# Will this change to a Trainium2 kernel pass its check?

The kernel runs 3 model parts in a row (retnet, hunyuan, clip) on the 8 cores of one Trainium2 chip. It is written with Tile and Bass and kept as a source tree under src/, which a build step joins into one file. The check builds it, runs it in the instruction-level simulator with the race detector on, and compares the outputs with a reference. The source before the change passes.

## The change

~~~diff
--- a/src/common/memory.py
+++ b/src/common/memory.py
@@ -93,8 +93,8 @@
         "sum_ps": "7",
     },
     "hunyuan": {
-        "cond": "5", "mod": "602", "heads": "7", "tp": "012", "qk": "34", "vv": "56", "tq": "7", "first_max": "012350123501",
-        "s": "017", "st": "24", "pv": "6", "memT": "01", "kv": "45", "kT": "6", "vectors": "6",
+        "cond": "5", "mod": "603", "heads": "7", "tp": "012", "qk": "34", "vv": "56", "tq": "7", "first_max": "013501351701",
+        "s": "017010101017017017", "st": "24", "pv": "6", "memT": "62", "kT": "6", "vectors": "6",
         "own": "12", "mixT": "3", "acc": "012", "cq": "01", "css": "2", "cs": "34730147", "ctp": "5", "cpv": "6", "m2T": "2",
         "co": "017", "mean": "3", "gate": "56", "var": "4", "bup": "7", "up": "012345", "x2": "67", "dn": "012345",
     },
--- a/src/hunyuan/cross.py
+++ b/src/hunyuan/cross.py
@@ -7,25 +7,28 @@
 from src.hunyuan.qkv import rms_of
 @scoped
 def text_turn(L, g):
-    nc = L.nc
+    L.memp[g] = tp = L.bank("memT", [128, 4, 256], BF)
+    for kk in range(4):
+        turn(L.nc, tp[:, kk, :].rearrange("p (i c) -> p i c", i=2), [L.memx[:, i, 4 * g + kk::8] for i in range(2)], L.ident)
+def text_copy(L, g):
     if g == 0:
         L.memT = L.tile("memT", [128, 8, M_TXT], BF)
-    tp = L.bank("memT", [128, 4, 256], BF)
-    for kk in range(4):
-        turn(nc, tp[:, kk, :].rearrange("p (i c) -> p i c", i=2), [L.memx[:, i, 4 * g + kk::8] for i in range(2)], L.ident)
-    (nc.vector.tensor_copy if g else nc.scalar.copy)(L.memT[:, 4 * g:4 * g + 4, :], tp[:])
+    L.nc.scalar.copy(L.memT[:, 4 * g:4 * g + 4, :], L.memp[g][:])
 @scoped
-def text_kv(L, i):
+def text_kv(L, i, half):
     nc = L.nc
-    kv = L.bank("kv", [128, 2, SL])
-    for kt in range(8):
+    if half == 0:
+        L.kv = L.bank("s", [128, 2, SL])
+    for kt in range(4 * half, 4 * half + 4):
         lhs = L.memT[:, kt, 128 * i:128 * i + 128]
-        accumulate(nc, [(kv[:, j, :], lhs, w[:, kt, :], j == 0 and kt == 0, kt == 7) for j, w in enumerate(L.wckv)])
-    z = L.scratch("z", [128, 4, E])
-    bias = L.bckv[:].rearrange("p (a e) -> p a e", e=E)
-    nc.vector.tensor_tensor(z[:], kv[:].rearrange("p a (h e) -> p (a h) e", e=E), bias, ALU.add)
-    nc.vector.tensor_copy(L.vc[:, i, :, 0:E], z[:, 2:4, :])
-    L.kz[i] = z
+        accumulate(nc, [(L.kv[:, j, :], lhs, w[:, kt, :], j == 0 and kt == 0, kt == 7) for j, w in enumerate(L.wckv)])
+    if half:
+        L.kz[i] = L.scratch("z", [128, 4, E])
+        nc.scalar.copy(L.kz[i][:], L.kv[:].rearrange("p a (h e) -> p (a h) e", e=E))
+def text_bias(L, i):
+    z, bias = L.kz[i], L.bckv[:].rearrange("p (a e) -> p a e", e=E)
+    L.nc.vector.tensor_tensor(L.vc[:, i, :, 0:E], z[:, 2:4, :], bias[:, 2:4, :], ALU.add)
+    L.nc.vector.tensor_tensor(z[:, 0:2, :], z[:, 0:2, :], bias[:, 0:2, :], ALU.add)
 @scoped
 def text_norm(L, i):
     k, kn = L.kz[i][:, 0:2, :], L.scratch("zn", [128, 4, E], BF)[:, 0:2, :]
--- a/src/hunyuan/layer.py
+++ b/src/hunyuan/layer.py
@@ -7,13 +7,13 @@
 from src.hunyuan.config import D, E, H, HALF, HT, KT, M_TXT, NT, OWN, RUN, SL
 from src.hunyuan.cross import (
     add_b_co, alloc_cross, co_part, cq_group, cq_norm, cross_scores, cross_turn, cross_values, text_gain, text_kv,
-    text_norm, text_share, text_turn, turn_mix2,
+    text_bias, text_copy, text_norm, text_share, text_turn, turn_mix2,
 )
 from src.hunyuan.ffn import (
     COLUMNS, HALVES, alloc_ffn, centre, deviation, down_columns, down_finish, down_matmul, gate_rows, hand_rows, own_gate,
     move_gate, parts_sent, prepare_up, residual_rows, send_part, split_gate, up_first, up_second,
 )
-from src.hunyuan.loads import load_attention, load_co, load_cross, load_down, load_ffn
+from src.hunyuan.loads import load_attention, load_co, load_down, load_ffn
 from src.hunyuan.mod import finish_mod, part_mod2, share_mod2, share_mod345
 from src.hunyuan.oproj import o_group, residual_base, turn_mix
 from src.hunyuan.plan import ORDER_ATTENTION, ORDER_CROSS, ORDER_HEADS, ORDER_OUTPUT
@@ -26,8 +26,8 @@
     "m": qk_norm, "k": qk_turn, "h": turn_head_vectors,
     "own": lambda L: own_tokens(L), "part": lambda L, _: part_mod2(L), "mod": lambda L, i=345: share_mod2(L) if i == 2 else share_mod345(L), "e": first_max,
     "E": exp_scores, "V": weigh_values, "M": score_max, "R": max_row, "X": share_mix,
-    "w": lambda L, bank, n: L.warm_pe(bank, n), "memT": text_turn,
-    "kv": text_kv, "kn": text_norm, "vec": turn_vectors, "f": finish_mod, "base": residual_base, "mix": turn_mix,
+    "w": lambda L, bank, n: L.warm_pe(bank, n), "memT": text_turn, "memC": text_copy,
+    "kv": text_kv, "kz": text_bias, "kn": text_norm, "vec": turn_vectors, "f": finish_mod, "base": residual_base, "mix": turn_mix,
     "gain": text_gain, "share": text_share,
     "o": lambda L, i: o_group(L, 4 * i),
     "cq": cq_group, "bco": add_b_co, "cn": cq_norm, "cs": cross_scores, "cT": cross_turn, "cv": cross_values,
@@ -64,7 +64,6 @@
     with nc.named_scope("self_attention"):
         run_words(L, ORDER_ATTENTION, STEPS)
 def output(L):
-    load_cross(L)
     L.nc.scalar.preload_act_table_set("natural_log_exp_and_others")
     L.xpT = L.tile("xpT", [128, KT, OWN])
     L.x1T = L.tile("x1T", [128, KT, OWN])
--- a/src/hunyuan/loads.py
+++ b/src/hunyuan/loads.py
@@ -66,11 +66,9 @@
 def load_attention(L):
     L.wo = square(L, "w_o", *3 * (L.areas["w_o_a"],), *3 * (L.areas["w_o_b"],), inner=KT)
     L.wcq = square(L, "w_cq", *6 * (L.areas["w_cq"],))
+    L.wm345, mod = plan_wmod(L, "mod345_", 33 * 128, 33 * 128, L.areas["w_mod345"], pieces=3)
     o, cq = L.wo.loads("w_o"), L.wcq.loads("w_cq")
-    L.stream.later(o[:3] + cq[:3] + o[3:] + cq[3:])
-def load_cross(L):
-    L.wm345, mod = plan_wmod(L, "mod345_", 33 * 128, 33 * 128, L.areas["w_mod345"], pieces=3)
-    L.stream.later(mod, seen=L.mixg[1])
+    L.stream.later(o[:3] + cq[:3] + o[3:] + cq[3:] + mod)
 def load_co(L):
     L.wco = square(L, "w_co", *3 * (L.areas["w_co_a"],), *3 * (L.areas["w_co_b"],))
     L.stream.later(L.wco.loads("w_co"), seen=L.Vall)
--- a/src/hunyuan/plan.py
+++ b/src/hunyuan/plan.py
@@ -1,14 +1,14 @@
 ORDER_HEADS = """
 t01 D s2 a2 q0 Y4 s3 z0 n0 a3 q1 Y5 stores t23 z1 n1 h q2 k0 s4 part2 mod2 z2 n2 a4 q3 t4 k1 s5 z3 a5 q4 k2 n3 open z4 t5 n4
-q5 z5 k3 v5 n5 b5 own e000 e001 k4 m5 e002 e100 k5 e101 e010 e011 e012 memT0
+q5 z5 k3 v5 n5 b5 own e000 e001 k4 m5 e002 e100 memT0 memT1 k5 memC0 e101 e010 e011 e012 memC1
 """
 ORDER_ATTENTION = """
-R0 e102 e110 E00 e111 e112 E01 M200 R1 E02 M201 M202 E10 M210 M211 V00 E11 M212 E12 V01 V02 R2 M300 M301 E20 M302 V10 M310
-E21 M311 V11 M312 E22 V12 X0 R3 memT1 V20 E30 V21 E31 V22 E32 V30 V31 V32 X1
+R0 e102 e110 E00 e111 e112 E01 M200 kv00 R1 E02 M201 M202 E10 M210 M211 kv01 V00 E11 M212 E12 V01 V02 R2 M300 M301 E20 M302
+V10 M310 E21 M311 V11 M312 kv10 E22 V12 X0 R3 kz0 kn0 V20 E30 kv11 V21 E31 V22 E32 kz1 kn1 V30 V31 V32 X1
 """
-ORDER_OUTPUT = "kv0 kn0 kv1 kn1 vec f21 base mix0 gain share wco mix1 o0 o1 o2"
+ORDER_OUTPUT = "gain share vec f21 base w73 mod w73 mix0 wco w72 mix1 o0 o1 o2"
 ORDER_CROSS = """
-cq0 bco cq1 cn0 cq2 cn1 cs0 cq3 cn2 cs1 cT0 load cs2 mod cv0 cn3 cT1 cs3 w32 cv1 cT2 w22 mT0 cv2 cT3
+cq0 bco cq1 cn0 cq2 cn1 cs0 cq3 cn2 cs1 cT0 load cs2 w22 cv0 cn3 cT1 cs3 w32 cv1 cT2 w22 mT0 cv2 cT3
 co0 cv3 mT1 co1 mT2 f33 sg w41 co2
 """
 
--- a/src/hunyuan/qkv.py
+++ b/src/hunyuan/qkv.py
@@ -100,5 +100,5 @@
     nc.gpsimd.memset(L.V[:, :, :, E:E + 1], 1.0)
 def alloc_qkv_phase(L):
     L.hT = L.tile("hT", [128, KT, T], BF)
-    L.st, L.xn, L.acc, L.vv, L.z, L.rms, L.qn, L.kn, L.kz = ({} for _ in range(9))
+    L.st, L.xn, L.acc, L.vv, L.z, L.rms, L.qn, L.kn, L.kz, L.memp = ({} for _ in range(10))
 
--- a/src/retnet/layer.py
+++ b/src/retnet/layer.py
@@ -17,7 +17,7 @@
     "g": g_proj, "rope": rope, "V": evac_v, "G": evac_g, "s": scores, "fade": fade_scores, "pv": values,
     "ln": norm_stats, "gate": norm_gate, "M": chain(turn_mix, share_mix), "T": turn_mix, "m": share_mix,
     "o": out_proj, "r": residual, "O": chain(out_proj, residual), "X": send_x1,
-    "U": chain(second_rms, up_proj, gelu), "t": turn_hid, "D": down_proj, "Y": chain(add_parts, hand_rows),
+    "N": second_rms, "U": chain(up_proj, gelu), "t": turn_hid, "D": down_proj, "Y": chain(add_parts, hand_rows),
 }
 def start(program, ins, out):
     L = Layer(program, ins, out)
--- a/src/retnet/plan.py
+++ b/src/retnet/plan.py
@@ -13,6 +13,6 @@
 qk5 gate4 M4 rope5 O0 v5 V5 X0 O1 s5 fade5 g5 G5 X1
 """
 ORDER_LAST_MIX = "pv5 ln5 o2 gate5 r2 T5"
-FFN_FIRST, FFN_SECOND, FFN_THIRD = "O3 X2 U0 X3", "O4 t0 U1 X4 O5", "t1 U2 D1 t2 Y0 U3 D2 t3 Y1"
-FFN_LAST = ("U4", "D3 t4 Y2"), ("U5", "D4 t5 Y3")
+FFN_FIRST, FFN_SECOND, FFN_THIRD = "O3 X2 N0 U0 X3", ("O4 t0 N1 U1", "X4 O5"), "t1 N2 U2 D1 t2 N3 Y0 U3 D2 t3 N4 Y1"
+FFN_LAST = ("U4", "D3 t4 N5 Y2"), ("U5", "D4 t5 Y3")
 
--- a/src/schedule.py
+++ b/src/schedule.py
@@ -34,8 +34,10 @@
     retnet.open_ffn(r, [h.m01], ["m01"])
     retnet.feed_forward(r, FFN_FIRST)
     hunyuan_loads.prefetch_qkv(h, [r.x1r[b] for b in (2, 3, 3)])
-    retnet.feed_forward(r, FFN_SECOND)
-    silu_cond(h)
+    for i, order in enumerate(FFN_SECOND):
+        retnet.feed_forward(r, order)
+        if i == 0:
+            silu_cond(h)
     retnet.open_rows(r, *hunyuan.early_exchanges(h))
     h.rows_block = r.rows_block
     alloc_heads(h)
~~~

## Review

The diff retargets PSUM banks for hunyuan in src/common/memory.py: "kv" disappears, "memT" becomes "62", "s" becomes an eighteen-digit string, and L.kv now takes its bank from "s". This read, from that hunk, asks where the areas such as w_mod345 are placed.

~~~text
$ cat -n src/common/memory.py | sed -n '1,80p'
1	END = 212832
2	AREAS = {"fixed": (0, 512)}
3	def place(layer, on, **sizes):
4	    at = AREAS[on][0] if isinstance(on, str) else on
5	    for name, size in sizes.items():
6	        AREAS[name if "." in name else f"{layer}.{name}"] = at, size
7	        at += size
8	place("retnet", 512, keep=20960)
9	place("retnet", 21504, w_o=16384, w_up=16384, landing=49152, small=2112, sends=5728, xts=24672, proj=56320, cycle=8192, attn=12288)
10	place("retnet", "retnet.landing", own_rows=1344, ga8=704, xown=22528, xr=16384, cs=3072, gap=3072, zero=1024, squares=1024)
11	place("retnet", "retnet.landing", part=24576, rows=24576)
12	place("retnet", "retnet.xts", xT=12288, xall=12384)
13	place("retnet", "retnet.xts", w_down=12288)
14	place("retnet", "retnet.proj", **{"hunyuan.w_mod01": 11264}, x1=4096)
15	place("retnet", 160512, recv=24576, tail=24704)
16	place("retnet", "retnet.sends", y=3072)
17	place("hunyuan", "retnet.keep", w_o_a=16896, own=4096)
18	place("hunyuan", "retnet.w_o", heads=8288, w_ck=2976, memx=4096, m2=512, hT=16896)
19	place("hunyuan", "retnet.w_o", gathered=16896, part=5632)
20	place("hunyuan", "hunyuan.part", w_o_b=14080, spare=1792)
21	place("hunyuan", "hunyuan.w_mod01", xn=11264)
22	place("hunyuan", "retnet.rows", x=24576)
23	place("hunyuan", "retnet.xall", w_qkv=11616)
24	place("hunyuan", "retnet.small", work=24640, middle=16896, text=13824, kept_a=32800, kept_b=18464, vectors=2784)
25	place("hunyuan", "hunyuan.work", lead=8288, pt=13824, mix=2112)
26	place("hunyuan", "retnet.w_down", w_mod2=8288)
27	place("hunyuan", "hunyuan.work", cross=24640)
28	place("hunyuan", "hunyuan.work", t4=2816, gap_t4=4352, xb=10688, u3=4608)
29	place("hunyuan", "hunyuan.text", gap_xn=2240, memT=4096, w_cv=3392, early=1920, m01=1024)
30	place("hunyuan", "hunyuan.text", second1=5184, second2=5888, gap_tok=640, x2tok=2112)
31	place("hunyuan", "retnet.landing", w_cq=30976, w_co_a=16896)
32	place("hunyuan", "hunyuan.middle", w_co_b=14080)
33	place("hunyuan", "hunyuan.w_o_a", w_up=16896)
34	place("hunyuan", "hunyuan.middle", w_mod345=16896)
35	place("hunyuan", "hunyuan.w_cq", w_down=16896, gate=5632, hid=9216, recv=16896)
36	place("hunyuan", "hunyuan.gate", part_b=5632)
37	place("hunyuan", 8192, part_c=5632, gsl2=704)
38	place("clip", "hunyuan.own", tokens_a=2816, **{"hunyuan.o_a": 1280})
39	place("clip", "hunyuan.recv", xn=5120)
40	place("clip", "hunyuan.w_up", late=15744, **{"hunyuan.o_b": 1152})
41	place("clip", "hunyuan.gathered", h0=6400, hid=6400, x=3200)
42	place("clip", "hunyuan.part", hm=6400, mix=2048, own=5120, temp=512)
43	place("clip", "hunyuan.spare", cols=1792)
44	place("clip", "hunyuan.w_down", w_up=25600, w_down=25600, gap_t4=768, smask=10240, probs=11008, other=7680)
45	place("clip", 135168, w_o_first=7680, pt=4096, recv=9600)
46	place("clip", "clip.recv", xn_a=2560)
47	place("clip", "clip.w_o_first", y=7680)
48	place("clip", "clip.tokens_a", ln=2816)
49	place("clip", "hunyuan.kept_a", w_qkv=20480, masks=2560, rows=960, tokens_bc=7680, yall=15360, ha=6400)
50	place("clip", "clip.tokens_bc", w_o=7680)
51	STAGES = {
52	    "retnet start": """
53	        fixed r.keep r.w_o r.w_up r.own_rows r.ga8 r.xown r.xr r.cs r.gap r.zero r.squares r.xT r.xall r.proj r.cycle r.attn""",
54	    "retnet attention": "fixed r.keep r.w_o r.w_up r.landing r.small r.sends r.w_down r.xall r.proj r.cycle r.attn",
55	    "retnet ffn": """
56	        fixed r.keep r.w_o r.w_up r.landing r.small r.sends r.w_down r.x1 r.recv r.tail
57	        h.w_mod01 h.w_qkv h.w_cv h.early h.m01 h.vectors""",
58	    "retnet rows": """
59	        fixed r.keep r.part r.rows r.small r.y r.w_down r.x1 r.recv r.tail
60	        h.m01 h.xn h.w_qkv h.heads h.w_ck h.memx h.m2 h.w_cv h.hT h.early h.vectors""",
61	    "hunyuan heads": """
62	        fixed h.hT h.own h.heads h.w_ck h.memx h.m2 h.m01 h.xn h.x h.w_qkv h.memT h.early h.w_mod2 h.w_cv h.kept_a h.kept_b h.vectors""",
63	    "hunyuan attention": """
64	        fixed h.w_o_a h.own h.heads h.w_ck h.memx h.m2 h.m01 h.w_o_b h.pt h.mix h.w_co_b h.memT h.w_cv h.kept_a h.kept_b h.vectors""",
65	    "hunyuan cross": "fixed h.w_o_a h.w_o_b h.w_cq h.w_co_a h.w_co_b h.cross h.second1 h.second2 h.x2tok h.kept_a h.kept_b h.vectors h.gathered",
66	    "hunyuan up": """
67	        fixed h.w_up h.gathered h.part h.w_down h.gate h.hid h.recv h.t4 h.xb h.u3 h.second2 h.x2tok h.kept_b h.vectors
68	        h.o_a c.xn_a
69	        c.tokens_a c.w_qkv c.masks c.rows c.tokens_bc c.cols c.other c.w_o_first""",
70	    "hunyuan down": """
71	        fixed h.part_c h.gsl2 h.o_a h.o_b h.part h.w_down h.part_b h.hid h.recv h.t4 h.x2tok h.kept_b h.vectors
72	        c.h0 c.hid c.x c.mix c.own c.temp c.smask c.probs c.pt c.xn_a
73	        c.tokens_a c.w_qkv c.masks c.rows c.tokens_bc c.cols c.other c.w_o_first""",
74	    "clip start": """
75	        fixed h.o_a h.o_b c.xn c.tokens_a c.h0 c.hid c.x c.hm c.mix c.own c.cols c.other c.w_o_first c.w_qkv c.masks c.rows
76	        c.tokens_bc c.yall c.ha""",
77	    "clip": """
78	        fixed h.o_a h.o_b c.late c.ln c.h0 c.hid c.x c.hm c.mix c.own c.cols c.w_up c.w_down c.other c.smask c.pt c.probs
79	        c.y c.recv c.temp c.w_qkv c.masks c.rows c.w_o c.yall c.ha""",
80	}
~~~

Lines 1 to 80 show areas, not banks: h.middle begins after h.work in retnet.small (line 24), and w_co_b (line 32) and w_mod345 (line 34) both start there. First hazards: w_mod345 sharing bytes with w_co_b, w_qkv (line 23) or xn (line 21). This read of the diff's load file asks what orders those loads.

~~~text
$ cat -n src/hunyuan/loads.py | sed -n '1,80p'
1	from src.common.names import BF
2	from src.common.order import known_at_end
3	from src.common.stream import Load
4	from src.common.weights import Tiled, as_rows, on_every, row_of, standing
5	from src.hunyuan.config import D, D_TXT, E, KT, SL
6	def early_vectors(L):
7	    ins = L.ins
8	    L.cond = L.tile("cond", [1, SL], BF)
9	    L.b01 = L.tile("b01", [128, 2, KT], BF)
10	    L.bqkv = L.tile("bqkv", [128, 3 * SL], BF)
11	    L.hrows = L.tile("hrows", [20, E], BF)
12	    spread = [on_every(L.bqkv[:, i * SL:(i + 1) * SL], ins[n]) for i, n in enumerate(("b_q", "b_k", "b_v"))]
13	    heads = [(L.hrows[i:i + 1, :], row_of(ins[n])) for i, n in enumerate(("g_qn", "g_kn", "g_cqn", "g_ckn"))]
14	    heads.append((L.hrows[4:20, :], ins["b_cq"].rearrange("(h e) -> h e", e=E)))
15	    b01 = [(L.b01[:, i, :], ins["b_mod"][i * D:(i + 1) * D].rearrange("(p t) -> p t", t=KT)) for i in range(2)]
16	    return [
17	        Load("cond", [(L.cond[:], ins["cond"][:, :])], [L.cond[:]]),
18	        Load("b01", b01, [L.b01[:]]),
19	        Load("bqkv", spread, [L.bqkv[:]]),
20	        Load("bqkv", heads, [L.hrows[:]]),
21	    ]
22	def plan_wmod(L, key, c0, n, area, pieces=1):
23	    m = n // pieces
24	    src, out, plan, late = L.ins["w_mod"], [], [], []
25	    for i in range(pieces):
26	        wa, wb = (area.tile(n, [rows, m], BF) for n, rows in (("wma", 128), ("wmb", 48)))
27	        cols = slice(c0 + i * m, c0 + i * m + m)
28	        plan.append(Load(f"{key}{i}", [(wa[:], src[0:128, cols])], [wa[:]]))
29	        late.append(Load(f"{key}b", [(wb[:], src[128:176, cols])], [wb[:]]))
30	        out.append((wa, wb))
31	    return out, plan + late
32	def plan_mod01(L):
33	    L.wm01, plan = plan_wmod(L, "mod01_", 0, 22 * 128, L.areas["w_mod01"], pieces=2)
34	    return plan
35	def prefetch(L, arrived):
36	    cond, *vectors = early_vectors(L)
37	    L.stream.load("hunyuan", [cond, *plan_mod01(L), *vectors], seen=arrived)
38	def prefetch_qkv(L, arrivals):
39	    L.wqkv = [Tiled(L.ins[n], standing("wqkv", L.areas["w_qkv"]), inner=KT) for n in ("w_q", "w_k", "w_v")]
40	    known_at_end(L.nc, [*(t for pieces in L.wm01 for t in pieces), L.cond, L.b01, L.bqkv, L.hrows])
41	    for w, arrived in zip(L.wqkv, arrivals):
42	        L.stream.later(w.loads("w_qkv"), seen=arrived)
43	def prefetch_text(L, arrived):
44	    L.memx = L.tile("memx", [128, 2, D_TXT], BF)
45	    L.wckv = [L.tile(n, [128, 8, SL], BF) for n in ("w_ck", "w_cv")]
46	    moves = [(w[:], L.ins[n].rearrange("(p t) n -> p t n", t=8)) for w, n in zip(L.wckv, ("w_ck", "w_cv"))]
47	    moves.append((L.memx[:], L.ins["mem"].rearrange("(t p) n -> p t n", p=128)))
48	    L.stream.later([Load("text", moves), *late_vectors(L, "vectors")], seen=arrived)
49	def late_vectors(L, key):
50	    ins = L.ins
51	    L.vrows = L.tile("vrows", [83, 128], BF)
52	    at, L.vcol, rows = 0, {}, []
53	    for name, lo in (("b_mod", 2 * D), ("b_o", 0), ("b_co", 0), ("b_down", 0), ("b_up", 0)):
54	        n = ins[name].shape[0] // 128 - lo // 128
55	        rows.append(as_rows(L.vrows, at, ins[name][lo:lo + 128 * n]))
56	        L.vcol[name] = at
57	        at += n
58	    L.bckv = L.tile("bckv", [128, 2 * SL], BF)
59	    spread = [on_every(L.bckv[:, i * SL:(i + 1) * SL], ins[n]) for i, n in enumerate(("b_ck", "b_cv"))]
60	    return [Load(key, rows, [L.vrows[:]]), Load(key, spread, [L.bckv[:]])]
61	def load_mod2(L, seen):
62	    L.wm2, plan = plan_wmod(L, "mod2_", 22 * 128, 11 * 128, L.areas["w_mod2"])
63	    L.stream.later(plan, seen=seen)
64	def square(L, name, *areas, inner=1):
65	    return Tiled(L.ins[name], standing(name, *areas), per=2, inner=inner)
66	def load_attention(L):
67	    L.wo = square(L, "w_o", *3 * (L.areas["w_o_a"],), *3 * (L.areas["w_o_b"],), inner=KT)
68	    L.wcq = square(L, "w_cq", *6 * (L.areas["w_cq"],))
69	    o, cq = L.wo.loads("w_o"), L.wcq.loads("w_cq")
70	    L.stream.later(o[:3] + cq[:3] + o[3:] + cq[3:])
71	def load_cross(L):
72	    L.wm345, mod = plan_wmod(L, "mod345_", 33 * 128, 33 * 128, L.areas["w_mod345"], pieces=3)
73	    L.stream.later(mod, seen=L.mixg[1])
74	def load_co(L):
75	    L.wco = square(L, "w_co", *3 * (L.areas["w_co_a"],), *3 * (L.areas["w_co_b"],))
76	    L.stream.later(L.wco.loads("w_co"), seen=L.Vall)
77	def load_ffn(L):
78	    L.wup = Tiled(L.ins["w_up"], standing("w_up", *4 * (L.areas["w_up"],)), per=3)
79	    L.wdn = Tiled(L.ins["w_down"], standing("w_down", *3 * (L.areas["w_down"],)), per=2)
80	    L.stream.later(L.wup.loads("w_up") + L.wdn.loads("w_down")[:2])
~~~

loads.py shows w_mod345 tiles come from area.tile (line 26) and are queued by L.stream.later, formerly with seen=L.mixg[1] (line 73), now without seen. Which waits protect the bytes shared with w_qkv, xn and w_co_b stays open. L.areas is the name to follow: this read of the arena file beside memory.py asks how an area hands out bytes.

~~~text
$ cat -n src/common/arena.py | sed -n '1,75p'
1	from src.common.memory import AREAS, BANKS, END
2	from src.common.names import F32
3	BANK = 2048
4	def size_of(shape, dtype):
5	    size = 4 if dtype == F32 else 2
6	    for n in shape[1:]:
7	        size *= n
8	    return -(-size // 32) * 32
9	class Arena:
10	    def __init__(self, tc, stack):
11	        self.sbuf = stack.enter_context(tc.sbuf_pool(name="arena", bufs=1))
12	        self.psum = stack.enter_context(tc.psum_pool(name="banks", bufs=1))
13	        self.serial = 0
14	    def at(self, name, shape, dtype, offset):
15	        assert offset + size_of(shape, dtype) <= END, name
16	        self.serial += 1
17	        return self.sbuf.tile(shape, dtype, name=f"{name}_{self.serial}", offset=offset)
18	    def bank(self, name, shape, dtype, b):
19	        self.serial += 1
20	        return self.psum.tile(shape, dtype, name=f"{name}_{self.serial}", offset=BANK * b)
21	class Banks:
22	    def __init__(self, arena, layer):
23	        self.arena, self.plan = arena, BANKS[layer]
24	        self.taken = dict.fromkeys(self.plan, 0)
25	    def __call__(self, name, shape, dtype=F32):
26	        k, self.taken[name] = self.taken[name], self.taken[name] + 1
27	        return self.arena.bank(name, shape, dtype, int(self.plan[name][k % len(self.plan[name])]))
28	class GivenBanks(Banks):
29	    given = ()
30	    def __call__(self, name, shape, dtype=F32):
31	        b, *self.given = self.given
32	        assert str(b) in self.plan[name], name
33	        return self.arena.bank(name, shape, dtype, b)
34	class Ring:
35	    def __init__(self, arena, name, first, size, n, shape, dtype):
36	        self.arena, self.name, self.first, self.size, self.n = arena, name, first, size, n
37	        self.shape, self.dtype, self.turn = shape, dtype, 0
38	    def next(self, shape=None, dtype=None):
39	        shape, dtype = shape or self.shape, dtype or self.dtype
40	        assert size_of(shape, dtype) <= self.size, self.name
41	        k, self.turn = self.turn, (self.turn + 1) % self.n
42	        return self.arena.at(self.name, shape, dtype, self.first + k * self.size)
43	class Area:
44	    def __init__(self, arena, name):
45	        self.arena, self.name = arena, name
46	        self.start, self.size = AREAS[name]
47	        self.used, self.rings = 0, {}
48	    def take(self, name, size, at=None):
49	        if at is None:
50	            at, self.used = self.used, self.used + size
51	        assert at + size <= self.size, (self.name, name, at, size, self.size)
52	        return self.start + at
53	    def tile(self, name, shape, dtype, at=None):
54	        return self.arena.at(name, shape, dtype, self.take(name, size_of(shape, dtype), at))
55	    def ring(self, name, shape, dtype, n, at=None, room=None):
56	        size = room or size_of(shape, dtype)
57	        return Ring(self.arena, name, self.take(name, n * size, at), size, n, shape, dtype)
58	    def turn(self, name, shape, dtype, n=2, room=None):
59	        if name not in self.rings:
60	            self.rings[name] = self.ring(name, shape, dtype, n, room=room)
61	        return self.rings[name].next(shape, dtype)
~~~

arena.py lines 18 to 27 show a bank tile placed at 2048*b, b the digit of its name's string at the name's count taken modulo the string's length (line 27), one counter per name, and lines 53 to 54 place area tiles at fixed offsets. So every user of "s", "first_max" and "memT" counts. This read from the diff's steps "e", "E", "V", "M" asks which words take which digits in attention.

~~~text
$ cat -n src/hunyuan/attn.py | sed -n '1,80p'
1	from src.common.matmul import product
2	from src.common.names import ACT, ALU, BF
3	from src.common.order import scoped
4	from src.common.softmax import negated_max, quotient
5	from src.hunyuan.config import E, NT, RUN, SL, T
6	def alloc_attention(L):
7	    L.units = [{"id": (hf, h), "neg": L.scratch("neg", [128, 3, 2])} for hf in range(2) for h in range(2)]
8	def alloc_mix(L):
9	    for hf in range(2):
10	        L.units[2 * hf]["mix"] = L.units[2 * hf + 1]["mix"] = L.scratch("mix", [128, 3, SL], BF)
11	def score_max(L, n, part, i, bank="s"):
12	    nc, u = L.nc, L.units[n]
13	    (hf, h), keys = u["id"], slice(part * T // 2, (part + 1) * T // 2)
14	    s = L.bank(bank, [128, 512])[:, 0:T // 2]
15	    product(nc, s, [(L.qT[:, h, 128 * (3 * hf + i):128 * (3 * hf + i) + 128], L.kT[:, h, keys])])
16	    negated_max(nc, u["neg"][:, i, part:part + 1], s)
17	@scoped
18	def first_max(L, n, part, i):
19	    score_max(L, n, part, i, "first_max")
20	def max_row(L, n):
21	    nc, u = L.nc, L.units[n]
22	    hf, h = u["id"]
23	    row = L.bank("s", [128, 384])
24	    neg = L.scratch("negb", [128, 3], BF)
25	    nc.vector.tensor_tensor(neg[:], u["neg"][:, :, 0], u["neg"][:, :, 1], ALU.min)
26	    for i in range(3):
27	        product(nc, row[96:97, 128 * i:128 * i + 128], [(neg[:, i:i + 1], L.ident[:])])
28	    nc.scalar.copy(L.qT[96:97, h, 384 * hf:384 * hf + 384], row[96:97, :])
29	def exp_scores(L, n, k):
30	    nc, u = L.nc, L.units[n]
31	    hf, h = u["id"]
32	    if k == 0:
33	        u["pt"] = L.scratch("pt", [128, NT, 384], BF)
34	    st = L.bank("st", [128, 2, 512])
35	    for j in range(2):
36	        product(nc, st[:, j, 0:384], [(L.kT[:, h, 128 * (2 * k + j):128 * (2 * k + j) + 128], L.qT[:, h, 384 * hf:384 * hf + 384])])
37	    nc.scalar.activation(u["pt"][:, 2 * k:2 * k + 2, :], st[:, :, 0:384], ACT.Exp)
38	def weigh_values(L, n, i):
39	    nc, u = L.nc, L.units[n]
40	    h = u["id"][1]
41	    if i == 0:
42	        u["pv"] = L.bank("pv", [128, 3, E + 1])
43	    product(nc, u["pv"][:, i, :], [(u["pt"][:, k, 128 * i:128 * i + 128], L.V[:, k, h, :]) for k in range(NT)])
44	    if i == 2:
45	        quotient(nc, u["mix"][:, :, E * h:E * h + E], u["pv"], L.scratch("rec", [128, 3])[:], E)
46	def share_mix(L, hf):
47	    L.block.broadcast(L.mixg[hf][:], L.units[2 * hf]["mix"][:], f"mix{hf}",
48	                      rearrange="R (S j) t f -> S (t j) R f", sizes={"j": RUN, "t": 3})
~~~

Counting the diff's ORDER_ATTENTION with attn.py lines 14, 23 and 34 gives kv00 bank 7 until kv01 and kv10 bank 1 until kv11, no "s" digit reusing either in between, st on banks 2 to 5. Open: scratch "z" and what text_norm writes. This read of cross.py asks for those.

~~~text
$ cat -n src/hunyuan/cross.py | sed -n '1,80p'
1	from src.common.matmul import accumulate, product, turn
2	from src.common.names import ACT, ALU, BF, each
3	from src.common.norm import rsqrt_ln
4	from src.common.order import scoped
5	from src.common.softmax import exp_rows, negated_max, quotient
6	from src.hunyuan.config import D, E, H, HALF, KT, M_TXT, OWN, SL
7	from src.hunyuan.qkv import rms_of
8	@scoped
9	def text_turn(L, g):
10	    nc = L.nc
11	    if g == 0:
12	        L.memT = L.tile("memT", [128, 8, M_TXT], BF)
13	    tp = L.bank("memT", [128, 4, 256], BF)
14	    for kk in range(4):
15	        turn(nc, tp[:, kk, :].rearrange("p (i c) -> p i c", i=2), [L.memx[:, i, 4 * g + kk::8] for i in range(2)], L.ident)
16	    (nc.vector.tensor_copy if g else nc.scalar.copy)(L.memT[:, 4 * g:4 * g + 4, :], tp[:])
17	@scoped
18	def text_kv(L, i):
19	    nc = L.nc
20	    kv = L.bank("kv", [128, 2, SL])
21	    for kt in range(8):
22	        lhs = L.memT[:, kt, 128 * i:128 * i + 128]
23	        accumulate(nc, [(kv[:, j, :], lhs, w[:, kt, :], j == 0 and kt == 0, kt == 7) for j, w in enumerate(L.wckv)])
24	    z = L.scratch("z", [128, 4, E])
25	    bias = L.bckv[:].rearrange("p (a e) -> p a e", e=E)
26	    nc.vector.tensor_tensor(z[:], kv[:].rearrange("p a (h e) -> p (a h) e", e=E), bias, ALU.add)
27	    nc.vector.tensor_copy(L.vc[:, i, :, 0:E], z[:, 2:4, :])
28	    L.kz[i] = z
29	@scoped
30	def text_norm(L, i):
31	    k, kn = L.kz[i][:, 0:2, :], L.scratch("zn", [128, 4, E], BF)[:, 0:2, :]
32	    L.nc.vector.tensor_tensor(kn, k, each(rms_of(L, k), E), ALU.mult)
33	    L.kn[i] = kn
34	@scoped
35	def text_gain(L):
36	    nc = L.nc
37	    tq = L.bank("kT", [128, 2, 2, 128], BF)
38	    turn(nc, tq[:].rearrange("p h i k -> p (h i) k"), [L.kn[i][:, h, :] for h in range(2) for i in range(2)], L.ident)
39	    nc.scalar.activation(L.kc[0:E, :, :].rearrange("p h (i k) -> p h i k", i=2), tq[0:E, :, :, :], ACT.Copy, scale=L.gk[:, 1:2])
40	def text_share(L):
41	    L.block.broadcast(L.Kall[0:E], L.kc[0:E], "k", repeat="R p h k -> S p R h k")
42	    L.block.broadcast(L.Vall[:], L.vc[:], "v", repeat="R p t h e -> S p R t h e")
43	PARTS = (0, 5), (5, 8), (8, KT)
44	def alloc_cross(L):
45	    L.mix2 = L.tile("mix2", [OWN, H, E], BF)
46	    L.mix2T = L.tile("mix2T", [128, KT, OWN], BF)
47	    L.x2b = L.tile("x2b", [128, KT, OWN], BF)
48	    L.csq = L.tile("csq", [128, 2, KT, HALF], BF)
49	    L.rq = L.tile("rq", [OWN, H])
50	    L.cq2, L.cp, L.cpT = {}, {}, {}
51	def add_b_co(L):
52	    b0 = L.vcol["b_co"]
53	    L.nc.vector.tensor_tensor(L.x1T[:], L.x1T[:], each(L.vecT[:, b0:b0 + KT], OWN), ALU.add)
54	@scoped
55	def cq_group(L, g):
56	    nc = L.nc
57	    acc = L.bank("cq", [128, 4, OWN])
58	    split = 8 if g == 0 else KT
59	    slots = []
60	    for k0, k1 in ((0, split), (split, KT)):
61	        for i in range(4):
62	            c0 = E * (4 * g + i)
63	            m = min(128, D - c0)
64	            for kt in range(k0, k1):
65	                slots.append((acc[0:m, i, :], L.wcq.row(kt)[:, c0:c0 + m], L.x1b[:, kt, :], i == 0 and kt == 0, kt == KT - 1))
66	    accumulate(nc, slots)
67	    hs = slice(4 * g, 4 * g + 4)
68	    nc.vector.tensor_tensor(L.qc[0:E, hs, :], acc[0:E, :, :], each(L.headT[:, 4 + 4 * g:8 + 4 * g], OWN), ALU.add)
69	    L.cq2[g] = L.scratch("q2", [E, 4, OWN], BF)
70	    nc.scalar.activation(L.cq2[g][:], L.qc[0:E, hs, :], ACT.Square)
71	@scoped
72	def cq_norm(L, g):
73	    nc = L.nc
74	    hs = slice(4 * g, 4 * g + 4)
75	    ss = L.bank("css", [OWN, 4])
76	    for i in range(4):
77	        product(nc, ss[:, i:i + 1], [(L.cq2[g][:, i, :], L.ones[0:E, 0:1])])
78	    rsqrt_ln(nc, L.rq[:, hs], ss[:], 1.0 / E, L.eps)
79	@scoped
80	def cross_scores(L, g):
~~~

text_norm now runs inside ORDER_ATTENTION, so its output tiles must exist by then. This read of layer.py, the file of the third to fifth hunks, asks where load_attention and alloc_cross are set up relative to the heads, attention, output and cross words.

~~~text
$ cat -n src/hunyuan/layer.py | sed -n '22,101p'
22	)
23	from src.hunyuan.vectors import setup_constants, turn_head_vectors, turn_vectors
24	STEPS = {
25	    "t": turn_tiles, "s": ln_stats, "a": ln_apply, "q": qkv_matmul, "v": v_matmul, "z": qk_bias, "b": v_bias, "n": qk_rms,
26	    "m": qk_norm, "k": qk_turn, "h": turn_head_vectors,
27	    "own": lambda L: own_tokens(L), "part": lambda L, _: part_mod2(L), "mod": lambda L, i=345: share_mod2(L) if i == 2 else share_mod345(L), "e": first_max,
28	    "E": exp_scores, "V": weigh_values, "M": score_max, "R": max_row, "X": share_mix,
29	    "w": lambda L, bank, n: L.warm_pe(bank, n), "memT": text_turn,
30	    "kv": text_kv, "kn": text_norm, "vec": turn_vectors, "f": finish_mod, "base": residual_base, "mix": turn_mix,
31	    "gain": text_gain, "share": text_share,
32	    "o": lambda L, i: o_group(L, 4 * i),
33	    "cq": cq_group, "bco": add_b_co, "cn": cq_norm, "cs": cross_scores, "cT": cross_turn, "cv": cross_values,
34	    "wco": load_co, "load": load_ffn, "sg": split_gate, "mT": turn_mix2, "co": co_part,
35	}
36	def early_exchanges(L):
37	    L.m2 = L.tile("m2", [128, 8, KT])
38	    return [L.m2], ["m2", "m2_read"]
39	def open_first(L):
40	    L.m345 = L.tile("m345", [128, 8, 3 * KT])
41	    L.Kall = L.tile("Kall", [128, 8, 2, M_TXT], BF)
42	    L.Vall = L.tile("Vall", [128, 8, 2, 2, E + 1], BF)
43	    L.mixg = [L.tile(f"mixg{hf}", [HALF, 8, SL], BF) for hf in range(2)]
44	    L.own = L.tile("own", [OWN, D], BF)
45	    landing = [L.m345, L.Kall, L.Vall, *L.mixg, L.own]
46	    L.block = L.first = L.exchange.open(landing, ["m345", "own", "k", "v", "mix0", "mix1"], reads=1, stream="ffn")
47	def own_tokens(L):
48	    own_rows(L.block, L.own[:], L.x, "own", RUN)
49	    L.block.release("own")
50	def prepare(L):
51	    alloc_qkv_phase(L)
52	    setup_constants(L)
53	def heads(L, more):
54	    alloc_attention(L)
55	    run_words(L, ORDER_HEADS, STEPS | more)
56	def attention(L):
57	    nc = L.nc
58	    L.kc = L.tile("kc", [128, 2, M_TXT], BF)
59	    L.vc = L.tile("vc", [128, 2, 2, E + 1], BF)
60	    nc.gpsimd.memset(L.vc[:, :, :, E:E + 1], 1.0)
61	    nc.gpsimd.memset(L.kc[64:128, :, :], 0.0)
62	    alloc_mix(L)
63	    load_attention(L)
64	    with nc.named_scope("self_attention"):
65	        run_words(L, ORDER_ATTENTION, STEPS)
66	def output(L):
67	    load_cross(L)
68	    L.nc.scalar.preload_act_table_set("natural_log_exp_and_others")
69	    L.xpT = L.tile("xpT", [128, KT, OWN])
70	    L.x1T = L.tile("x1T", [128, KT, OWN])
71	    L.x1b = L.tile("x1b", [128, KT, OWN], BF)
72	    L.mixT = L.tile("mixT", [128, KT, OWN], BF)
73	    run_words(L, ORDER_OUTPUT, STEPS)
74	def open_second(L):
75	    L.rstd = L.tile("rstd", [128, OWN])
76	    L.qc = L.tile("qc", [E, H, OWN], BF)
77	    L.cT = L.tile("cT", [128, 2, KT, HALF], BF)
78	    L.x2rows = L.tile("x2rows", [OWN, D], BF)
79	    L.rall = L.tile("rall", [128, 8, OWN])
80	    L.x2tok = L.tile("x2tok", [128, NT, SL], BF)
81	    L.cAll = [L.tile("cAll", [128, 8, KT, HALF], BF) for _ in range(2)]
82	    L.block = L.exchange.open([*L.cAll, L.rall, L.x2tok], numbered(c=3) + ["rall", "x2"])
83	def cross(L):
84	    open_second(L)
85	    L.x2T = L.xpT
86	    alloc_cross(L)
87	    run_words(L, ORDER_CROSS, STEPS)
88	def second_norm(L, open_next):
89	    centre(L)
90	    for i, (k0, k1) in enumerate(((0, 3), (3, KT))):
91	        L.block.broadcast(L.cAll[0][:, :, k0:k1, :], L.cT[:, 0, k0:k1, :], f"c{i}", repeat="R p m t -> S p R m t")
92	    for g in (0, 4, 8):
93	        gate_rows(L, g)
94	    deviation(L)
95	    L.block.broadcast(L.rall[:], L.rstd[:], "rall", repeat="R p t -> S p R t")
96	    L.block.broadcast(L.cAll[1][:], L.cT[:, 1, :, :], "c2", repeat="R p m t -> S p R m t")
97	    load_down(L)
98	    L.second = L.block
99	    open_next()
100	    L.nc.scalar.preload_act_table(ACT.Gelu_apprx_tanh)
101	    alloc_ffn(L)
~~~

kc and vc are allocated in layer.py lines 58 to 59 and the kz words come after, so their existence is closed; load_attention (line 63) now allocates w_mod345 after ORDER_HEADS is emitted. What dropping seen loses is open. This read of the stream file, imported at loads.py line 3, asks that.

~~~text
$ cat -n src/common/stream.py | sed -n '1,70p'
1	from contextlib import contextmanager
2	from dataclasses import dataclass, field
3	from src.common.order import after, seen_by
4	@dataclass
5	class Load:
6	    key: str
7	    moves: list
8	    tiles: list = field(default_factory=list)
9	    lane: str = "bulk"
10	    after: str = ""
11	@dataclass
12	class Gate:
13	    sem: object
14	class Stream:
15	    RING = 30
16	    def __init__(self, tc):
17	        self.tc, self.nc = tc, tc.nc
18	        self.queues = {"bulk": tc.nc.sync, "early": tc.nc.scalar, "own": tc.nc.gpsimd}
19	        self.ring = [tc.alloc_semaphore(f"stream{i}") for i in range(self.RING)]
20	        self.gates = 0
21	        self.sems = {}
22	        self.flight = []
23	    def gate(self):
24	        self.gates += 1
25	        return self.tc.alloc_semaphore(f"gate{self.gates}")
26	    def take(self, keys):
27	        assert len(keys) <= self.RING, keys
28	        taken = dict(zip(keys, self.ring))
29	        self.ring = self.ring[len(keys):] + self.ring[:len(keys)]
30	        return taken
31	    @contextmanager
32	    def section(self, name, plan, done=None):
33	        loads = [x for x in plan if isinstance(x, Load)]
34	        counts = {}
35	        for x in loads:
36	            counts[x.key] = counts.get(x.key, 0) + 16 * len(x.moves)
37	        own = dict.fromkeys(x.key for x in loads if x.lane == "own")
38	        self.sems = self.take([key for key in counts if key not in own])
39	        done = {} if done is None else done
40	        for key, sem in self.sems.items():
41	            done[sem, counts[key]] = [t for x in loads if x.key == key for t in x.tiles]
42	        self.sems |= {key: self.tc.alloc_semaphore(f"own_{key}") for key in own}
43	        with self.nc.named_scope("load_" + name), self.tc.tile_critical(name="load_" + name, done=done):
44	            for item in plan:
45	                if isinstance(item, Gate):
46	                    self.nc.sync.wait_ge(item.sem, 1)
47	                    continue
48	                queue = self.queues[item.lane]
49	                if item.after:
50	                    queue.wait_ge(self.sems[item.after], counts[item.after])
51	                for out, src in item.moves:
52	                    queue.dma_start(out=out, in_=src).then_inc(self.sems[item.key], 16)
53	            yield self.sems
54	    def load(self, name, plan, seen=None):
55	        if seen is not None:
56	            seen_by(self.nc.sync, [seen])
57	        with self.section(name, plan):
58	            pass
59	    def hold(self, engine, key):
60	        with self.tc.tile_critical(name=f"hold_{key}", done={}):
61	            engine.wait_ge(self.sems[key], 16)
62	    def later(self, plan, seen=None, behind=None):
63	        if seen is not None:
64	            seen_by(self.nc.sync, [seen])
65	        for item in plan:
66	            for out, src in item.moves:
67	                dma = self.queues[item.lane].dma_start(out=out, in_=src)
68	                if behind is not None:
69	                    after(self.tc, dma, behind, "loads go between the exchanges")
70	    def paced(self, out, src, depth, due=None):
~~~

Second open matter: word mod moves from ORDER_CROSS, where L.block is the second exchange (layer.py line 82), to ORDER_OUTPUT, and takes PSUM bank 3 instead of 2. This read of mod.py, imported in the diff's layer.py hunk, asks which banks and tiles part_mod2 uses.

~~~text
$ cat -n src/hunyuan/mod.py | sed -n '1,60p'
1	from src.common.matmul import accumulate, product, split
2	from src.common.names import ACT, ALU, AX, BF
3	from src.common.order import scoped
4	from src.hunyuan.config import D, KT, SL
5	COLS = [slice(128 * j, 128 * j + 128) for j in range(KT)]
6	@scoped
7	def silu_cond(L):
8	    nc = L.nc
9	    c = L.bank("cond", [128, 2])
10	    product(nc, c[:, 0:1], [(L.cond[0:1, 0:128], L.ones[0:1, 0:1])])
11	    product(nc, c[0:48, 1:2], [(L.cond[0:1, 128:SL], L.ones[0:1, 0:1])])
12	    t = L.tile("silt", [128, 2])
13	    L.sil = L.tile("sil", [128, 2, 2], BF)
14	    nc.vector.memset(t[:], 0.0)
15	    nc.scalar.activation(t[:, 0:1], c[:, 0:1], ACT.Tanh, scale=0.5)
16	    nc.scalar.activation(t[0:48, 1:2], c[0:48, 1:2], ACT.Tanh, scale=0.5)
17	    nc.vector.tensor_scalar(t[:], t[:], 0.5, 0.5, ALU.mult, ALU.add)
18	    nc.vector.tensor_tensor(t[:, 0:1], t[:, 0:1], c[:, 0:1], ALU.mult)
19	    nc.vector.tensor_tensor(t[0:48, 1:2], t[0:48, 1:2], c[0:48, 1:2], ALU.mult)
20	    split(nc, L.sil, t[:])
21	def natural_log(L):
22	    L.nc.scalar.preload_act_table_set("natural_log_exp_and_others")
23	def mod_matmuls(L, pieces, cols, part, at_once=None):
24	    nc, n = L.nc, len(cols)
25	    ps = L.bank("mod", [128, len(pieces) * n, 2])
26	    for k, rows in ((0, 128), (1, 48)):
27	        slots = [(ps[:, i * n + j, :], w[k][:, c], L.sil[0:rows, k, :], i + j + k == 0, k == 1)
28	                 for i, w in enumerate(pieces) for j, c in enumerate(cols)]
29	        step = at_once if at_once and k == 0 else len(slots)
30	        for at in range(0, len(slots), step):
31	            accumulate(nc, slots[at:at + step])
32	            if step < len(slots):
33	                yield
34	    nc.vector.tensor_reduce(part, ps[:], AX.X, ALU.add)
35	@scoped
36	def mod_matvec(L, pieces, cols, part):
37	    for _ in mod_matmuls(L, pieces, cols, part):
38	        pass
39	def mod_finish(L, every, dst, bias):
40	    nc = L.nc
41	    nc.vector.tensor_reduce(dst, every.rearrange("p r t -> p t r"), AX.X, ALU.add)
42	    nc.vector.tensor_tensor(dst, dst, bias, ALU.add)
43	def mod01_tiles(L):
44	    L.m01 = L.tile("m01", [128, 8, 2 * KT])
45	    L.part01 = L.tile("part01", [128, 2 * KT])
46	    L.mod01 = L.tile("mod01", [128, 2 * KT])
47	def matmuls_mod01(L):
48	    return mod_matmuls(L, L.wm01, [slice(t, D, KT) for t in range(KT)], L.part01[:], at_once=2)
49	def share_mod01(L, block, matmuls):
50	    for _ in matmuls:
51	        pass
52	    block.broadcast(L.m01[:], L.part01[:], "m01", repeat="R p t -> S p R t")
53	def finish_mod01(L):
54	    mod_finish(L, L.m01[:], L.mod01[:], L.b01[:].rearrange("p i t -> p (i t)"))
55	    L.nc.vector.tensor_scalar(L.mod01[:, KT:], L.mod01[:, KT:], 1.0, None, ALU.add)
56	def part_mod2(L):
57	    L.part2 = L.tile("part2", [128, KT])
58	    mod_matvec(L, L.wm2, COLS, L.part2[:])
59	def share_mod2(L):
60	    L.rows_block.broadcast(L.m2[:], L.part2[:], "m2", read="m2_read", repeat="R p t -> S p R t")
~~~

Third open matter: text_copy now runs after k5 while memT tiles hold banks 6 and 2, and kz lives across other scratch words. This read of the qkv file in the diff asks which banks and scratch rings qk_turn, qk_norm, v_bias and rms_of take between memT0 and memC1, and between kz and kn.

~~~text
$ cat -n src/hunyuan/qkv.py | sed -n '28,104p'
28	            turn(nc, tpv[:, kk, :].rearrange("p (i c) -> p i c", i=n), [xh[:, g + kk::KT] for xh in xhs], L.ident)
29	        for kk in range(k):
30	            kt = g + kk
31	            dst = L.hT[:, kt, 128 * t0:128 * (t0 + n)]
32	            sc, sh = L.mod01[:, KT + kt:KT + kt + 1], L.mod01[:, kt:kt + 1]
33	            if act:
34	                nc.scalar.activation(dst, tpv[:, kk, :], ACT.Identity, bias=sh, scale=sc)
35	            else:
36	                nc.vector.tensor_scalar(dst, tpv[:, kk, :], sc, sh, ALU.mult, ALU.add)
37	def lhs(L, tt, kt):
38	    return L.hT[:, kt, 128 * tt:128 * tt + 128]
39	@scoped
40	def qkv_matmul(L, tt):
41	    qk = L.acc[tt] = L.bank("qk", [128, 2, SL])
42	    vv = None if tt == LAST else L.bank("vv", [128, SL])
43	    L.vv[tt] = vv
44	    for kt in range(KT):
45	        for i in range(2):
46	            accumulate(L.nc, [(qk[:, i, :], lhs(L, tt, kt), L.wqkv[i].row(kt), i == 0 and kt == 0, kt == KT - 1)])
47	        if vv is not None:
48	            product(L.nc, vv[:], [(lhs(L, tt, kt), L.wqkv[2].row(kt))], opens=kt == 0, closes=kt == KT - 1)
49	@scoped
50	def v_matmul(L, tt):
51	    L.vv[tt] = L.bank("vv", [128, SL])
52	    product(L.nc, L.vv[tt][:], [(lhs(L, tt, kt), L.wqkv[2].row(kt)) for kt in range(KT)])
53	@scoped
54	def qk_bias(L, tt):
55	    z = L.z[tt] = L.scratch("z", [128, 4, E])
56	    bias = L.bqkv[:].rearrange("p (a e) -> p a e", e=E)
57	    L.nc.vector.tensor_tensor(z[:], L.acc[tt][:].rearrange("p a (h e) -> p (a h) e", e=E), bias[:, 0:4, :], ALU.add)
58	    if tt != LAST:
59	        v_bias(L, tt)
60	def v_bias(L, tt):
61	    bias = L.bqkv[:].rearrange("p (a e) -> p a e", e=E)
62	    L.nc.vector.tensor_tensor(L.V[:, tt, :, 0:E], L.vv[tt][:].rearrange("p (a e) -> p a e", e=E), bias[:, 4:6, :], ALU.add)
63	@scoped
64	def qk_rms(L, tt):
65	    L.rms[tt] = rms_of(L, L.z[tt][:])
66	    if tt != LAST:
67	        qk_norm(L, tt, L.nc.gpsimd)
68	def qk_norm(L, tt, engine=None):
69	    L.qn[tt] = L.scratch("zn", [128, 4, E], BF)[:]
70	    (engine or L.nc.vector).tensor_tensor(L.qn[tt], L.z[tt][:], each(L.rms[tt], E), ALU.mult)
71	@scoped
72	def qk_turn(L, tt):
73	    nc, qn = L.nc, L.qn[tt]
74	    tq = L.bank("tq", [128, 4, 128], BF)
75	    turn(nc, tq, [qn[:, i, :] for i in range(4)], L.ident)
76	    cols = slice(128 * tt, 128 * tt + 128)
77	    q, k = L.qT[0:E, :, cols], L.kT[0:E, :, cols]
78	    if tt == LAST - 2:
79	        nc.vector.tensor_copy(q, tq[0:E, 0:2, :])
80	        nc.vector.tensor_scalar(k, tq[0:E, 2:4, :], L.gk[:, 0:1], None, ALU.mult)
81	    else:
82	        nc.scalar.copy(q, tq[0:E, 0:2, :])
83	        nc.scalar.activation(k, tq[0:E, 2:4, :], ACT.Copy, scale=L.gk[:, 0:1])
84	def rms_of(L, z):
85	    rows, n = z.shape[0], z.shape[1]
86	    ss = L.scratch("ss", [128, 4])[0:rows, 0:n]
87	    for i in range(n):
88	        sq = L.scratch("sq", [128, E], BF)[0:rows, :]
89	        L.nc.scalar.activation(sq, z[:, i, :], ACT.Square, accum_out=ss[:, i:i + 1])
90	    rsqrt_ln(L.nc, ss, ss, 1.0 / E, L.eps)
91	    return ss
92	def alloc_heads(L):
93	    nc = L.nc
94	    L.qT = L.tile("qT", [128, 2, T], BF)
95	    L.kT = L.tile("kT", [128, 2, T], BF)
96	    L.V = L.tile("V", [128, NT, 2, E + 1], BF)
97	    nc.gpsimd.memset(L.qT[64:128, :, :], 0.0)
98	    nc.gpsimd.memset(L.kT[64:128, :, :], 0.0)
99	    nc.gpsimd.memset(L.kT[96:97, :, :], 1.0)
100	    nc.gpsimd.memset(L.V[:, :, :, E:E + 1], 1.0)
101	def alloc_qkv_phase(L):
102	    L.hT = L.tile("hT", [128, KT, T], BF)
103	    L.st, L.xn, L.acc, L.vv, L.z, L.rms, L.qn, L.kn, L.kz = ({} for _ in range(9))
~~~

qkv.py line 74 gives qk_turn bank name "tq", digit 7, so k5 leaves memT banks 6 and 2 alone; line 103's kz dictionary is set beforehand. stream.py lines 63 to 67 show seen holding only the sync queue. Still open: the split of U into N and U, silu_cond's bank 5, and the rings of "z" and "zn". This grep, from those names in the diff, asks where each is defined.

~~~text
$ grep -rnE 'def (second_rms|up_proj|gelu|add_parts|hand_rows|share_mod345|known_at_end|seen_by|warm_pe|feed_forward|scratch)\b|["'"'"']z["'"'"']|["'"'"']zn["'"'"']|\bz=|\bzn=|["'"'"']sil["'"'"']|["'"'"']silt["'"'"']' src
src/retnet/layer.py:61:def feed_forward(L, order):
src/retnet/ffn.py:6:def up_proj(L, b):
src/retnet/ffn.py:11:def gelu(L, b):
src/retnet/ffn.py:27:def add_parts(L, b):
src/retnet/ffn.py:40:def hand_rows(L, b):
src/retnet/out.py:27:def second_rms(L, b):
src/hunyuan/cross.py:24:    z = L.scratch("z", [128, 4, E])
src/hunyuan/cross.py:31:    k, kn = L.kz[i][:, 0:2, :], L.scratch("zn", [128, 4, E], BF)[:, 0:2, :]
src/hunyuan/config.py:26:    "cond": "early", "b01": "early", "bqkv": "early", "sil": "early", "part01": "early",
src/hunyuan/config.py:39:    **{name: ("kept_b", 2) for name in ("sq", "rec", "cneg", "crec")}, "lnst": ("kept_b", 3), "z": ("kept_b", 3),
src/hunyuan/config.py:40:    **{name: ("kept_b", 4) for name in ("ss", "zn", "neg", "negb")},
src/hunyuan/config.py:47:    def warm_pe(self, bank, n):
src/hunyuan/layer.py:25:    "t": turn_tiles, "s": ln_stats, "a": ln_apply, "q": qkv_matmul, "v": v_matmul, "z": qk_bias, "b": v_bias, "n": qk_rms,
src/hunyuan/mod.py:12:    t = L.tile("silt", [128, 2])
src/hunyuan/mod.py:13:    L.sil = L.tile("sil", [128, 2, 2], BF)
src/hunyuan/mod.py:63:def share_mod345(L):
src/hunyuan/ffn.py:130:def hand_rows(L, tt, tokens):
src/hunyuan/qkv.py:55:    z = L.z[tt] = L.scratch("z", [128, 4, E])
src/hunyuan/qkv.py:69:    L.qn[tt] = L.scratch("zn", [128, 4, E], BF)[:]
src/common/order.py:7:def seen_by(engine, tiles):
src/common/order.py:9:def known_at_end(nc, tiles):
src/common/program.py:47:    def scratch(self, name, shape, dtype=F32):
~~~

The grep answered it: config.py lines 39 to 40 put "z" in kept_b with 3 slots and "zn" and "ss" with 4, so kz and kn survive until kn and gain; second_rms is retnet/out.py line 27 and up_proj ffn.py line 6. This grep, from words N and U, asks which banks second_rms and up_proj take.

~~~text
$ grep -rnE 'bank\(|rms|rinv|rstd|\br2\b|scratch\("(h|x|s|r|u|g)|def (up_proj|gelu|turn_hid|down_proj|add_parts|hand_rows|feed_forward|open_rows|out_proj|residual|send_x1)' src/retnet
src/retnet/proj.py:12:            L.qk_ps[b] = L.bank("qk_ps", [P, 4, P])
src/retnet/proj.py:18:        ps = getattr(L, banks)[b] = L.bank(banks, [P, DV], F32)
src/retnet/proj.py:37:    L.sg[b] = L.scratch("sg", [P, DV], BF)
src/retnet/config.py:36:    **{name: ("small", 2) for name in ("bn", "mv", "ve", "negm", "rstd", "shift", "x1b", "ss2", "mse2", "rs2")},
src/retnet/startup.py:12:        self.v, self.g = ([L.bank(n, [P, DV]) for _ in FIRST] for n in ("v_ps", "g_ps"))
src/retnet/startup.py:13:        self.qk = [L.bank("qk_ps", [P, 4, P]) for _ in range(2)]
src/retnet/layer.py:9:from src.retnet.out import out_proj, residual, second_rms, send_x1
src/retnet/layer.py:20:    "U": chain(second_rms, up_proj, gelu), "t": turn_hid, "D": down_proj, "Y": chain(add_parts, hand_rows),
src/retnet/layer.py:56:def open_rows(L, landing, slots):
src/retnet/layer.py:61:def feed_forward(L, order):
src/retnet/attn.py:6:    L.st_ps[b] = [L.bank("st_ps", [P, 4, P]) for _ in range(0, b + 1, 4)]
src/retnet/attn.py:19:    L.mix_ps[b] = L.bank("mix_ps", [P, DV])
src/retnet/attn.py:26:    ve, negm, rstd, shift = (L.scratch(n, [P, 1]) for n in ("ve", "negm", "rstd", "shift"))
src/retnet/attn.py:29:    rsqrt_pow(nc, rstd[:], ve[:], L.neghalf[:])
src/retnet/attn.py:30:    nc.gpsimd.tensor_tensor(out=shift[:], in0=negm[:], in1=rstd[:], op=ALU.mult)
src/retnet/attn.py:31:    L.ln[b] = rstd, shift
src/retnet/attn.py:34:    rstd, shift = L.ln[b]
src/retnet/attn.py:36:    nc.scalar.activation(mix[:], L.mix_ps[b][:], ACT.Identity, scale=rstd[:], bias=shift[:])
src/retnet/attn.py:39:    ps = L.bank(name + "_ps", [P, NE, P], BF)
src/retnet/plan.py:15:ORDER_LAST_MIX = "pv5 ln5 o2 gate5 r2 T5"
src/retnet/ffn.py:6:def up_proj(L, b):
src/retnet/ffn.py:7:    L.u_ps[b] = L.bank("u_ps", [P, DV])
src/retnet/ffn.py:11:def gelu(L, b):
src/retnet/ffn.py:12:    L.hid[b] = L.scratch("hid", [P, DV], BF)
src/retnet/ffn.py:14:def turn_hid(L, b):
src/retnet/ffn.py:16:def down_proj(L, b):
src/retnet/ffn.py:20:        ps = L.bank("d_ps", [P, DV])
src/retnet/ffn.py:27:def add_parts(L, b):
src/retnet/ffn.py:36:        ps = L.bank("sum_ps", [P, CW])
src/retnet/ffn.py:40:def hand_rows(L, b):
src/retnet/out.py:5:def out_proj(L, b):
src/retnet/out.py:6:    L.o_ps[b] = L.bank("o_ps", [P, CW])
src/retnet/out.py:8:def residual(L, b):
src/retnet/out.py:10:    L.x1b[b] = L.scratch("x1b", [P, CW], BF)
src/retnet/out.py:14:    L.x1s[b] = L.scratch("x1s", [P, NJ * P + 2], U16)
src/retnet/out.py:15:    junk = L.scratch("x1junk", [P, CW], BF)
src/retnet/out.py:17:def send_x1(L, b):
src/retnet/out.py:19:    ps = L.bank("x1_ps", [P, NJ, P], BF)
src/retnet/out.py:27:def second_rms(L, b):
~~~

The bank digits of retnet are needed for silu_cond's earlier "cond" tile in bank 5 and for N before U. This read of memory.py, from the hunk at line 93, asks for the retnet and hunyuan bank strings as they stand before the change.

~~~text
$ cat -n src/common/memory.py | sed -n '81,112p'
81	def check(stage, names):
82	    full = {"r": "retnet", "h": "hunyuan", "c": "clip"}
83	    spans = [(*AREAS[".".join(full.get(part, part) for part in name.split("."))], name) for name in names.split()]
84	    spans.sort()
85	    for (at, size, name), (start, _, other) in zip(spans, [*spans[1:], (END, 0, "the end")]):
86	        assert at % 32 == 0 and at + size <= start, (stage, name, other)
87	for item in STAGES.items():
88	    check(*item)
89	BANKS = {
90	    "retnet": {
91	        "v_ps": "076000", "g_ps": "543226", "qk_ps": "212613", "st_ps": "27175724", "mix_ps": "045341", "mixT_ps": "534660",
92	        "o_ps": "175767", "x1_ps": "532323", "u_ps": "454545", "hidT_ps": "111113", "d_ps": "0270" + 4 * "0267" + "6734",
93	        "sum_ps": "7",
94	    },
95	    "hunyuan": {
96	        "cond": "5", "mod": "602", "heads": "7", "tp": "012", "qk": "34", "vv": "56", "tq": "7", "first_max": "012350123501",
97	        "s": "017", "st": "24", "pv": "6", "memT": "01", "kv": "45", "kT": "6", "vectors": "6",
98	        "own": "12", "mixT": "3", "acc": "012", "cq": "01", "css": "2", "cs": "34730147", "ctp": "5", "cpv": "6", "m2T": "2",
99	        "co": "017", "mean": "3", "gate": "56", "var": "4", "bup": "7", "up": "012345", "x2": "67", "dn": "012345",
100	    },
101	    "clip": {"t": "120", "mm": "345", "s": "67"},
102	}
~~~

The grep showed u_ps taken in up_proj (ffn.py line 7), no bank in second_rms, and small rings of 2 slots at config.py line 36; its lines did not show what second_rms feeds or where X5 is called. memory.py line 92 gives u_ps 454545, so U1 holds bank 5 and its gelu follows inside U. Does the changed kernel pass the check?

## Verdict

1. The change moves text keys and values into attention, loads w_mod345 earlier, runs mod in ORDER_OUTPUT, moves silu_cond and splits N from U.
2. PSUM "s" weighs most. By arena.py 25-27, attn.py 14 and 23, 18 takes match 18 digits: kv00 gets bank 7, next taken by M301 after kv01; kv10 gets bank 1, not retaken before kv11. R3 gets 7. st covers banks 2 to 5. Closed.
3. memT holds banks 6 and 2; first_max digits between are 0, 1, 3, 5, and k5 uses tq bank 7 (qkv.py 74). Closed.
4. kz, zn and ss have 3, 4 and 4 slots (hunyuan config.py 39-40); kc and vc exist (layer.py 58-59). Closed.
5. w_mod345 shares bytes with w_co_b, xn and w_qkv (memory.py 21-34). It is now allocated after ORDER_HEADS is emitted, and mod precedes wco. stream.py 63-67 shows seen holding only the sync queue. Tile's wait for the older readers was not read; likely sufficient.
6. mod uses bank 3 before mix0's mixT. The body of share_mod345 was not read; likely it sends through the first exchange, since layer.py 46 declares m345.
7. cond takes bank 5 after U1's gelu; X4 and O5 take 2 and 7. Closed for those words.
8. No second N falls between an N and its U, but second_rms's body and X5's place were not read: open, likely harmless. The kernel likely passes.

Forecast: passes.

## The check

~~~text
tile_stack_retnet_hunyuan_clip_b.py: 50 modules, 3125 lines
Relative error of output 0 in the simulator: 4.580e-03
Relative error of output 1 in the simulator: 5.366e-03
Relative error of output 2 in the simulator: 6.734e-03
1 passed
~~~

## What the pass rests on

The check answered it: one passed, the largest relative error 6.734e-03. The "s" digits likely matter most, since L.kv stays open from kv00 to kv01 while R1, M201, M202, M210 and M211 take banks. This grep, from arena.py line 20's psum.tile, asks how Tile treats a slot whose older tile has a later user.

~~~text
$ grep -rnE 'deadlocked waiting|waiting for tile slot|released? (tile|slot)|def (release|_release|tile_release|wait_for_slot|schedule_instruction)|last use|program order' lib/concourse
(library or docs, not printed)
~~~

The grep did not answer it. This grep in docs asks whether the scheduler may move kv01 ahead of R1 on its engine, and what a full slot does.

~~~text
$ grep -rnE '[Rr]eorder|priorit|deadlock|tile slot|program order|waits? for (the )?release|overlap.*(tile|offset)|offset=' docs
(library or docs, not printed)
~~~

The grep answered it: 02-tile.md, near line 110, says the default scheduler lets a ready instruction go ahead of a waiting one, so a shared bank between kv00 and kv01 likely only costs time. Lines 48 and 61 describe offset tiles. This read of 02-tile.md asks when a later tile's first write cannot be ordered after an earlier tile's users.

~~~text
$ cat -n docs/trainium-docs/programming-models/02-tile.md | sed -n '44,114p'
(library or docs, not printed)
~~~

Lines 48 and 110 of 02-tile.md answered it: a first write waits for the older tile's last use, and a ready instruction may pass a waiting one, so the bank digits alone likely cannot fail. What remains is the order of write and read on memT. Does kv01 reading memT before memC1 writes its second half fail the check?

The change separates the copy into memT (text_copy) from the turns that fill its PSUM tile (text_turn); the matmuls that read memT (text_kv) were a separate word before too. Half 1 of text_kv reads memT columns 4 to 7, which memC1 writes. With memC1 behind kv01, the copy becomes a write after a read, and kv01 multiplies bytes that memT has not received; a bad read should follow, since the area shares bytes with older tiles such as retnet x1.

~~~diff
--- a/src/hunyuan/plan.py
+++ b/src/hunyuan/plan.py
@@ -1,9 +1,9 @@
 ORDER_HEADS = """
 t01 D s2 a2 q0 Y4 s3 z0 n0 a3 q1 Y5 stores t23 z1 n1 h q2 k0 s4 part2 mod2 z2 n2 a4 q3 t4 k1 s5 z3 a5 q4 k2 n3 open z4 t5 n4
-q5 z5 k3 v5 n5 b5 own e000 e001 k4 m5 e002 e100 memT0 memT1 k5 memC0 e101 e010 e011 e012 memC1
+q5 z5 k3 v5 n5 b5 own e000 e001 k4 m5 e002 e100 memT0 memT1 k5 memC0 e101 e010 e011 e012
 """
 ORDER_ATTENTION = """
-R0 e102 e110 E00 e111 e112 E01 M200 kv00 R1 E02 M201 M202 E10 M210 M211 kv01 V00 E11 M212 E12 V01 V02 R2 M300 M301 E20 M302
+R0 e102 e110 E00 e111 e112 E01 M200 kv00 R1 E02 M201 M202 E10 M210 M211 kv01 memC1 V00 E11 M212 E12 V01 V02 R2 M300 M301 E20 M302
 V10 M310 E21 M311 V11 M312 kv10 E22 V12 X0 R3 kz0 kn0 V20 E30 kv11 V21 E31 V22 E32 kz1 kn1 V30 V31 V32 X1
 """
 ORDER_OUTPUT = "gain share vec f21 base w73 mod w73 mix0 wco w72 mix1 o0 o1 o2"
~~~

Bad read: the check should stop at a matmul of kv01 that reads the second half of memT before it is written, with a message on uninitialized or conflicting bytes, likely in the simulator rather than at the build.

~~~text
tile_stack_retnet_hunyuan_clip_b.py: 50 modules, 3125 lines
E   concourse.bass_interp.DeadlockException: Deadlock detected!
E   Tile st_484_3253 (needed by I-3254, InstMatmult from src/common/matmul.py:6) is waiting for a slot of tag 'offset=4096 bytes=4096 bufs=1 align_bytes=32' of pool 'banks' (bufs=1); live tiles on the bytes of that tag's free slots: memT_450_3159.
E   If tiles on the same bytes must be live at the same time, give one of them other bytes, for example with offset= or a larger ring window.
Core 0 deadlocked waiting for tile slot st_484_3253 (space=PSUM, bytes=524288, tag=Some("offset=4096 bytes=4096 bufs=1 align_bytes=32_banks_98")) in I-3254
(cores stuck: [0]; every core's waits and its program are in check.log)
1 failed
~~~

## Why

memT1's PSUM tile takes bank 2 (src/common/memory.py, "memT": "62"). In the changed kernel memC1 copies it out in ORDER_HEADS, before E00 puts st on banks 2 and 3. The try wrote memC1 behind kv01, after E00, whose exp is also on nc.scalar; the build stopped with an st tile at offset 4096, bank 2, waiting for a live memT tile. The runs do not isolate the "s" digits, w_mod345, mod, silu_cond or N.

The try slipped in letting a ready instruction pass a waiting one: src/schedule.py:18 runs the kernel inside tc.manual_schedule() without engines=, where, per 02-tile.md, each engine issues in written order.

In both passing versions each memT bank tile was copied out before later words placed another tile on its bank; with memT1's copy moved behind such words, the build deadlocked.

Read before the verdict: src/common/memory.py:1-80, src/hunyuan/loads.py:1-80, src/common/arena.py:1-75, src/hunyuan/attn.py:1-80, src/hunyuan/cross.py:1-80, src/hunyuan/layer.py:22-101, src/common/stream.py:1-70, src/hunyuan/mod.py:1-60, src/hunyuan/qkv.py:28-104, src/common/memory.py:81-112.
